# Will this change to a Trainium2 kernel pass its check?

The kernel runs 4 model parts in a row (lintf, samvit, mingru, tinystar) on the 8 cores of one Trainium2 chip. It is written with Tile and Bass and kept as a source tree under src/, which a build step joins into one file. The check builds it, runs it in the instruction-level simulator with the race detector on, and compares the outputs with a reference. The source before the change passes.

## The change

~~~diff
--- a/src/common/stream.py
+++ b/src/common/stream.py
@@ -1,5 +1,7 @@
+from src.common.isa import F32
 from src.common.lanes import Mark
 RING = 24
+IN_FLIGHT = 1_100_000
 class Batch:
     def __init__(self, name, loads, queue="sync"):
         self.name, self.loads, self.queue = name, loads, queue
@@ -10,7 +12,7 @@
         self.order, self.issued = [], 0
         self.begin()
     def begin(self):
-        self.count, self.live, self.done = [0] * RING, {}, []
+        self.count, self.live, self.done, self.flying = [0] * RING, {}, [], []
     def add(self, batches):
         self.order += batches
     def add_first(self, batches):
@@ -32,15 +34,27 @@
         if self.count[slot]:
             engine.wait_ge(self.ring[slot], self.count[slot])
         for dst, src in batch.loads:
+            self.count[slot] += 16
+            if batch.queue == "sync":
+                self.make_room(size_of(dst), Mark(self.ring[slot], self.count[slot]))
             engine.dma_start(out=dst, in_=src).then_inc(self.ring[slot], 16)
-        self.count[slot] += 16 * len(batch.loads)
         mark = self.live[batch.name] = Mark(self.ring[slot], self.count[slot])
         self.done += [(mark, dst) for dst, _ in batch.loads]
         return mark
+    def make_room(self, size, mark):
+        while self.flying and sum(n for n, _ in self.flying) + size > IN_FLIGHT:
+            _, oldest = self.flying.pop(0)
+            self.nc.sync.wait_ge(oldest.sem, oldest.count)
+        self.flying.append((size, mark))
     def mark(self, *names):
         return [self.live.get(n) for n in names]
     def finish(self, done):
         for mark, ap in self.done:
             t = ap.tensor
             done.setdefault((mark.sem, mark.count), []).append(t[tuple(slice(None) for _ in t.shape)])
+def size_of(ap):
+    n = 4 if ap.dtype == F32 else 2
+    for k in ap.shape:
+        n *= k
+    return n
 
--- a/src/common/vectors.py
+++ b/src/common/vectors.py
@@ -9,6 +9,8 @@
     if joined:
         return [src[0:512, :].rearrange("(p k) n -> p k n", k=4), src[512:768, :].rearrange("(p k) n -> p k n", k=2)]
     return src.rearrange("(p k) n -> p k n", p=128)
+def pieces(tile, src, first, last, step):
+    return [(tile[:, k : k + step, :], src[:, k : k + step, :]) for k in range(first, last, step)]
 def wide_loads(vectors, stack):
     return [(stack[i : i + 1, : v.shape[0]], v.rearrange("(a n) -> a n", a=1)) for i, v in enumerate(vectors)]
 def tall_loads(vectors, stack):
--- a/src/lintf/loads.py
+++ b/src/lintf/loads.py
@@ -1,5 +1,5 @@
 from src.common.stream import Batch
-from src.common.vectors import tall_loads, tiled, wide_loads
+from src.common.vectors import pieces, tall_loads, tiled, wide_loads
 from src.lintf import config as C
 def batches(p):
     i, t = (lambda n: p.ins["lintf_" + n]), p.t
@@ -18,6 +18,6 @@
     ups = [Batch(f"l.up{k}", [(t("l.up")[:, k, :], up[:, k, :])]) for k in range(4)]
     vec = wide_loads([i(n) for n in C.WIDE_M], t("l.wide_m")) + tall_loads([i("b_mup")], t("l.tall"))
     out += [ups[0], Batch("l.vec", vec), Batch("l.rows2", rows[3:]), *ups[1:]]
-    out += [Batch(f"l.down{c}", [(t("l.down")[:, 8 * c : 8 * c + 8, :], down[:, 8 * c : 8 * c + 8, :])]) for c in range(2)]
+    out += [Batch(f"l.down{c}", pieces(t("l.down"), down, 8 * c, 8 * c + 8, 4)) for c in range(2)]
     return out
 
--- a/src/mingru/loads.py
+++ b/src/mingru/loads.py
@@ -1,9 +1,10 @@
 from src.common.stream import Batch
-from src.common.vectors import tall_loads, tiled
+from src.common.vectors import pieces, tall_loads, tiled
 from src.mingru import config as C
 def batches(p):
     i, t = (lambda n: p.ins["mingru_" + n]), p.t
-    plain = lambda name, src: Batch("m." + name, [(t("m." + name), i(src).rearrange("(k p) n -> p k n", p=128))])
+    plain = lambda name, src: Batch("m." + name, pieces(t("m." + name), i(src).rearrange("(k p) n -> p k n", p=128), 0, i(src).shape[0] // 128, 4))
+    split = lambda name, src: Batch("m." + name, pieces(t("m." + name), tiled(i(src)), 0, 4, 1))
     w = lambda name, src: Batch("m." + name, [(t("m." + name), tiled(i(src)))])
     row = lambda n: i(n).rearrange("(a n) -> a n", a=1)
     small = Batch("m.vec", tall_loads([i("b_u"), i("b_f")], t("m.vec")) + [
@@ -12,5 +13,5 @@
         (t("m.gm"), row("g_m").to_broadcast([C.ROWS, C.WIDTH])),
     ])
     own = [small, w("wf", "w_f"), w("wu", "w_u"), w("wy", "w_y"), plain("wo", "w_o")]
-    return own, [w("gate", "w_mgate"), w("up", "w_mup"), plain("down", "w_mdown")]
+    return own, [split("gate", "w_mgate"), split("up", "w_mup"), plain("down", "w_mdown")]
 
--- a/src/samvit/loads.py
+++ b/src/samvit/loads.py
@@ -1,6 +1,6 @@
 from concourse import bass
 from src.common.stream import Batch
-from src.common.vectors import tall_loads, tiled, wide_loads
+from src.common.vectors import pieces, tall_loads, tiled, wide_loads
 from src.samvit import config as C
 def batches(p, core):
     i, t = (lambda n: p.ins["samvit_" + n]), p.t
@@ -18,9 +18,9 @@
         w("wv", "w_v"),
         Batch("s.own", [(t("s.own"), pick(half))]),
         Batch("s.far", [(t("s.far"), pick(1 - half))]),
-        *[Batch(f"s.up{c}", [(t("s.up")[:, 2 * c : 2 * c + 2, :], up[:, 2 * c : 2 * c + 2, :])]) for c in range(3)],
+        *[Batch(f"s.up{c}", pieces(t("s.up"), up, 2 * c, 2 * c + 2, 1)) for c in range(3)],
     ]
     return first, [
-        *[Batch(f"s.down{c}", [(t("s.down")[:, 6 * c : 6 * c + 6, :], down[:, 6 * c : 6 * c + 6, :])]) for c in range(2)],
+        *[Batch(f"s.down{c}", pieces(t("s.down"), down, 6 * c, 6 * c + 6, 2)) for c in range(2)],
     ]
 
~~~

## Review

The diff changes Batch issue in src/common/stream.py and splits several weight loads into pieces. How does the unchanged src/common/stream.py wait on ring slots, count increments and hand out marks?

~~~text
$ cat -n src/common/stream.py | sed -n '1,60p'
1	from src.common.lanes import Mark
2	RING = 24
3	class Batch:
4	    def __init__(self, name, loads, queue="sync"):
5	        self.name, self.loads, self.queue = name, loads, queue
6	class Stream:
7	    def __init__(self, program):
8	        self.nc = program.nc
9	        self.ring = [program.tc.alloc_semaphore(f"load{i}") for i in range(RING)]
10	        self.order, self.issued = [], 0
11	        self.begin()
12	    def begin(self):
13	        self.count, self.live, self.done = [0] * RING, {}, []
14	    def add(self, batches):
15	        self.order += batches
16	    def add_first(self, batches):
17	        self.order[:0] = batches
18	    def through(self, name, after=None):
19	        self.hold(after)
20	        while True:
21	            batch = self.order.pop(0)
22	            self.issue(batch)
23	            if batch.name == name:
24	                return
25	    def hold(self, mark):
26	        if mark is not None:
27	            self.nc.sync.wait_ge(mark.sem, mark.count)
28	    def issue(self, batch):
29	        slot = self.issued % RING
30	        self.issued += 1
31	        engine = getattr(self.nc, batch.queue)
32	        if self.count[slot]:
33	            engine.wait_ge(self.ring[slot], self.count[slot])
34	        for dst, src in batch.loads:
35	            engine.dma_start(out=dst, in_=src).then_inc(self.ring[slot], 16)
36	        self.count[slot] += 16 * len(batch.loads)
37	        mark = self.live[batch.name] = Mark(self.ring[slot], self.count[slot])
38	        self.done += [(mark, dst) for dst, _ in batch.loads]
39	        return mark
40	    def mark(self, *names):
41	        return [self.live.get(n) for n in names]
42	    def finish(self, done):
43	        for mark, ap in self.done:
44	            t = ap.tensor
45	            done.setdefault((mark.sem, mark.count), []).append(t[tuple(slice(None) for _ in t.shape)])
~~~

Before the change Stream.issue waits only on the ring slot's full count (lines 32-33), and marks carry the whole batch's count (line 37). Hazards the change could open: make_room waiting on a part count that sibling pieces can reach; sync blocking; pieces missing rows; count resets. The names that the changed lines rely on need their definitions. Where do F32 and the tiles m.down, m.gate, m.up, m.wo, s.up, s.down, l.down get set in src?

~~~text
$ grep -rnE 'F32 =|"(m\.(down|gate|up|wo)|s\.(up|down)|l\.(down|up))"|w_m?(down|gate|up|o)\b' src
src/main.py:5:    for n in ("w_q", "w_k", "w_v", "w_up"):
src/main.py:9:    spec["samvit_pos_bias"] = spec["samvit_w_down"] = ("core_a", None)
src/main.py:13:    spec["tinystar_w_up"], spec["tinystar_b_up"], spec["tinystar_w_down"] = (None, ALL), (ALL,), (ALL, None)
src/tinystar/loads.py:41:    return *own, first, [plain("wo", "w_o"), Batch("t.up", [(t("t.up"), tiled(i("w_up")))]), plain("down", "w_down")]
src/samvit/mlp.py:47:    hid = up_gelu(p, t("s.hid"), t("s.h2T"), t("s.up"), t("s.cols"), C.BIAS_UP, (0, 1, 6, 7), h2, [p.stream.mark("s.up0", "s.up1", "s.up2")] * 3)
src/samvit/mlp.py:50:        steps += [(t("s.hid")[:, j, :], t("s.down")[:, j, C.COLS[c]], hid[j], p.stream.mark(f"s.down{j // 6}")) for j in range(12)]
src/samvit/plan.py:18:        ("s.up", (128, 6, 1536), BF16),
src/samvit/plan.py:19:        ("s.down", (128, 12, 768), BF16),
src/samvit/loads.py:9:    halves = i("w_o").rearrange("(a k p) n -> a p k n", a=2, p=128)
src/samvit/loads.py:11:    up, down = tiled(i("w_up")), i("w_down").rearrange("(k p) n -> p k n", p=128)
src/samvit/loads.py:21:        *[Batch(f"s.up{c}", [(t("s.up")[:, 2 * c : 2 * c + 2, :], up[:, 2 * c : 2 * c + 2, :])]) for c in range(3)],
src/samvit/loads.py:24:        *[Batch(f"s.down{c}", [(t("s.down")[:, 6 * c : 6 * c + 6, :], down[:, 6 * c : 6 * c + 6, :])]) for c in range(2)],
src/schedule.py:71:            p.stream.through("m.gate", after=halves.here)
src/schedule.py:76:            p.stream.through("m.up", after=pieces.here)
src/schedule.py:81:            p.stream.through("m.down", after=trail.here)
src/common/isa.py:2:F32 = mybir.dt.float32
src/mingru/mlp.py:25:    x1 = onto(p, 0, turned_product(p, p.bank[2], t("m.wo"), steps, rows, 4, trail.there), 2)
src/mingru/mlp.py:35:        for b, w in ((gb, t("m.gate")), (ub, t("m.up"))):
src/mingru/mlp.py:38:                m = chain(p, p.bank[b].ap[:, n * rows : n * rows + rows], [(w[:, k, j * 128 : j * 128 + 128], t("m.h2T")[:, k, :]) for k in range(4)], [h2, p.stream.mark("m.gate", "m.up"), p.bank[b].free])
src/mingru/mlp.py:43:    steps = [(j, t("m.hid")[:, j, :], hid[j // 4], p.stream.mark("m.down")) for j in range(12)]
src/mingru/mlp.py:44:    m = onto(p, 1, turned_product(p, p.bank[0], t("m.down"), steps, rows, 4), 0, xn)
src/mingru/plan.py:18:        ("m.wo", (128, 8, 512), BF16),
src/mingru/plan.py:21:        ("m.gate", (128, 4, 1536), BF16),
src/mingru/plan.py:22:        ("m.up", (128, 4, 1536), BF16),
src/mingru/plan.py:23:        ("m.down", (128, 12, 512), BF16),
src/mingru/loads.py:14:    own = [small, w("wf", "w_f"), w("wu", "w_u"), w("wy", "w_y"), plain("wo", "w_o")]
src/mingru/loads.py:15:    return own, [w("gate", "w_mgate"), w("up", "w_mup"), plain("down", "w_mdown")]
src/lintf/mlp.py:31:    hid = up_gelu(p, t("l.hid"), t("l.h2T"), t("l.up"), t("l.cols"), C.BIAS_UP, (0, 1, 2, 3), h2, [p.stream.mark("l.up0", "l.up1", "l.up2", "l.up3")] * 4)
src/lintf/mlp.py:32:    steps = [(t("l.hid")[:, j, :], t("l.down")[:, j, :], hid[j], p.stream.mark(f"l.down{j // 8}")) for j in range(16)]
src/lintf/plan.py:17:        ("l.up", (128, 4, 2048), BF16),
src/lintf/plan.py:18:        ("l.down", (128, 16, 512), BF16),
src/lintf/loads.py:15:        w("wo", "w_o"),
src/lintf/loads.py:17:    up, down = tiled(i("w_mup")), i("w_mdown").rearrange("(k p) n -> p k n", p=128)
src/lintf/loads.py:18:    ups = [Batch(f"l.up{k}", [(t("l.up")[:, k, :], up[:, k, :])]) for k in range(4)]
src/lintf/loads.py:21:    out += [Batch(f"l.down{c}", [(t("l.down")[:, 8 * c : 8 * c + 8, :], down[:, 8 * c : 8 * c + 8, :])]) for c in range(2)]
~~~

The race detector's rule for a wait that several increments can meet decides the part-count hazard. Which lines of docs/ speak of waits on partial DMA counts on a shared semaphore?

~~~text
$ grep -rnE 'SemaphoreRace|semaphore race|same semaphore|partial(ly)? (count|sum)|race detector|intermediate (value|count)' docs
(library or docs, not printed)
~~~

The grep in docs pointed to docs/trainium-docs/engines/05-dma-engines.md line 152, on two DMAs in flight that share one semaphore. What does that passage say around lines 140-165 about a partial wait?

~~~text
$ cat -n docs/trainium-docs/engines/05-dma-engines.md | sed -n '138,166p'
(library or docs, not printed)
~~~

Docs page 05-dma-engines.md, lines 147-152, says a transfer is spread over at most 16 engines that complete separately (on HWDGE the issuing sequencer adds the increments of the engines left out), so with two transfers in flight on one semaphore, early increments of the later one can help to meet the earlier one's count. For the count resets: where do sections begin and end, and who calls begin and finish, in src/common?

~~~text
$ grep -rnE 'begin\(|finish\(|def section|tile_critical|\.issue\(|sem_clear|alloc_semaphore|flying|Mark\(' src
src/common/stream.py:9:        self.ring = [program.tc.alloc_semaphore(f"load{i}") for i in range(RING)]
src/common/stream.py:11:        self.begin()
src/common/stream.py:12:    def begin(self):
src/common/stream.py:22:            self.issue(batch)
src/common/stream.py:37:        mark = self.live[batch.name] = Mark(self.ring[slot], self.count[slot])
src/common/stream.py:42:    def finish(self, done):
src/common/lanes.py:9:        return lambda *args, **how: self.lane.issue(op, False, args, how)
src/common/lanes.py:14:        self.begin()
src/common/lanes.py:15:    def begin(self):
src/common/lanes.py:36:        return Mark(self.sem, self.count)
src/common/lanes.py:38:        return lambda *args, **how: self.issue(op, True, args, how)
src/common/exchange.py:11:    return [p.tc.alloc_semaphore(f"{name}_{end}", fresh=True) for end in ("in", "out")]
src/common/exchange.py:14:    return Sent(Mark(sent, m), Mark(arrived, n))
src/common/program.py:15:        self.lanes = {k: Lane(k, e, tc.alloc_semaphore("lane_" + k)) for k, e in engines.items()}
src/common/program.py:25:    def section(self, name):
src/common/program.py:28:        with self.tc.tile_critical(name=name, done=done):
src/common/program.py:30:                lane.begin()
src/common/program.py:33:            self.stream.begin()
src/common/program.py:36:            self.stream.finish(done)
src/common/program.py:46:    def finish(self, ap, mark):
~~~

The grep over all of src shows sections made in src/common/program.py lines 25-36, with stream.begin at 33 and stream.finish at 36. What happens at those lines to counts and loads between sections?

~~~text
$ cat -n src/common/program.py | sed -n '1,60p'
1	from contextlib import contextmanager
2	from src.common.arena import Arena
3	from src.common.lanes import EPOCH, Lane
4	from src.common.stream import Stream
5	class Bank:
6	    def __init__(self, ap):
7	        self.ap, self.free = ap, None
8	class Program:
9	    def __init__(self, tc, ins, outs, plan, stack):
10	        self.tc, self.nc = tc, tc.nc
11	        nc = tc.nc
12	        self.ins = {k: v[tuple(slice(None) for _ in v.shape)] for k, v in ins.items()}
13	        self.outs = [v[:, :] for v in outs]
14	        engines = dict(pe=nc.tensor, act=nc.scalar, dve=nc.vector, pool=nc.gpsimd)
15	        self.lanes = {k: Lane(k, e, tc.alloc_semaphore("lane_" + k)) for k, e in engines.items()}
16	        self.pe, self.act, self.dve, self.pool = (self.lanes[k] for k in engines)
17	        self.arena = Arena(tc, plan, stack)
18	        self.pairs = self.arena.pairs
19	        self.bank = [Bank(self.pairs[i // 2][:, i % 2, :]) for i in range(8)]
20	        self.stream = Stream(self)
21	        self.entered = False
22	    def t(self, name):
23	        return self.arena.ap(name)
24	    @contextmanager
25	    def section(self, name):
26	        done = {}
27	        EPOCH[0] += 1
28	        with self.tc.tile_critical(name=name, done=done):
29	            for lane in self.lanes.values():
30	                lane.begin()
31	            for bank in self.bank:
32	                bank.free = None
33	            self.stream.begin()
34	            self.finished, self.foreign = {}, []
35	            yield
36	            self.stream.finish(done)
37	            for sem, count, ap in self.foreign:
38	                done.setdefault((sem, count), []).append(whole(ap))
39	            for lane in self.lanes.values():
40	                assert lane.covered, f"{name}: the last instructions of {lane.name} raise nothing"
41	                if lane.count:
42	                    late = [whole(a) for n, a in lane.touched.items() if n not in self.finished]
43	                    done.setdefault((lane.sem, lane.count), []).extend(late)
44	            for tensor, mark in self.finished.values():
45	                done.setdefault((mark.sem, mark.count), []).append(tensor)
46	    def finish(self, ap, mark):
47	        self.finished[ap.tensor.name] = (whole(ap), mark)
48	def whole(ap):
49	    t = ap.tensor
50	    return t[tuple(slice(None) for _ in t.shape)]
~~~

program.py lines 28-36 show tile_critical opening each section, with counts emptied at 33 and loads handed to Tile at 36; they do not show the clearing, which stays open. What batches and queues does src/lintf/loads.py issue before the first split, l.down0?

~~~text
$ cat -n src/lintf/loads.py | sed -n '1,30p'
1	from src.common.stream import Batch
2	from src.common.vectors import tall_loads, tiled, wide_loads
3	from src.lintf import config as C
4	def batches(p):
5	    i, t = (lambda n: p.ins["lintf_" + n]), p.t
6	    w = lambda name, src: Batch("l." + name, [(t("l." + name), tiled(i(src)))])
7	    rows = wide_loads([i(n) for n in C.ROWS], t("l.rows"))
8	    out = [
9	        Batch("l.x", [(t("l.x"), i("x"))]),
10	        Batch("l.wide_a", wide_loads([i(n) for n in C.WIDE_A], t("l.wide_a")), "scalar"),
11	        Batch("l.rows", rows[:3], "scalar"),
12	        w("wk", "w_k"),
13	        w("wv", "w_v"),
14	        w("wq", "w_q"),
15	        w("wo", "w_o"),
16	    ]
17	    up, down = tiled(i("w_mup")), i("w_mdown").rearrange("(k p) n -> p k n", p=128)
18	    ups = [Batch(f"l.up{k}", [(t("l.up")[:, k, :], up[:, k, :])]) for k in range(4)]
19	    vec = wide_loads([i(n) for n in C.WIDE_M], t("l.wide_m")) + tall_loads([i("b_mup")], t("l.tall"))
20	    out += [ups[0], Batch("l.vec", vec), Batch("l.rows2", rows[3:]), *ups[1:]]
21	    out += [Batch(f"l.down{c}", [(t("l.down")[:, 8 * c : 8 * c + 8, :], down[:, 8 * c : 8 * c + 8, :])]) for c in range(2)]
22	    return out
~~~

The loads.py lines 15-21 show l.up3 then l.down0 and l.down1 on sync, so l.down1's first piece can pop l.down0's first piece. Whether the detector objects to that wait, which guards no read, is open. Which lines of the programming-model pages speak of waits while another increment of the semaphore is in flight?

~~~text
$ grep -rnE '(wait|increment|inc).{0,160}(in flight|unordered|not ordered|race|raises|reject)|(in flight|race).{0,160}(wait_ge|then_inc|increment)' docs/trainium-docs/programming-models
(library or docs, not printed)
~~~

The grep pointed to docs/trainium-docs/programming-models/02-tile.md lines 135-180, the section on critical sections. What do those lines demand of semaphores in a body: waits on part counts and clearing between sections?

~~~text
$ cat -n docs/trainium-docs/programming-models/02-tile.md | sed -n '128,182p'
(library or docs, not printed)
~~~

Line 157 of 02-tile.md says that for a listed semaphore Tile raises the body's own wait_ge by the count at entry; lines 157 and 168 do not speak of part-count waits. Whether the detector refuses such waits stays open. Which lines of lib speak of the detector rejecting signals or increments?

~~~text
$ grep -rnE 'race detector.{0,120}(reject|refus|report|raise|flag|sees|accept|count|sem)|(reject|report|raise|flag)[a-z]* .{0,60}(increment|semaphore).{0,60}(order|race|flight)' lib/concourse
(library or docs, not printed)
~~~

The grep pointed to one place, lib/concourse/kernels/custom_comms/integration.py line 438. What condition does it name for the detector to reject a signal on a semaphore?

~~~text
$ cat -n lib/concourse/kernels/custom_comms/integration.py | sed -n '428,446p'
(library or docs, not printed)
~~~

Integration.py lines 436-439 speak of the next signal on the semaphores of a barrier between cores, not of waits on DMA counts, so they settle nothing here. A second hazard: whether the split pieces cover the old views depends on tiled and on the load helpers. What views do src/common/vectors.py lines 1-22 build?

~~~text
$ cat -n src/common/vectors.py | sed -n '1,24p'
1	from src.common.isa import BF16
2	def every(step, k, start=0):
3	    return slice(start + k, start + 128 * step, step)
4	FOUR = [every(4, k) for k in range(4)]
5	SIX = [every(6, k) for k in range(6)]
6	JOINED = FOUR + [every(2, k, 512) for k in range(2)]
7	REPEATED = FOUR + [every(2, k) for k in range(2)]
8	def tiled(src, joined=False):
9	    if joined:
10	        return [src[0:512, :].rearrange("(p k) n -> p k n", k=4), src[512:768, :].rearrange("(p k) n -> p k n", k=2)]
11	    return src.rearrange("(p k) n -> p k n", p=128)
12	def wide_loads(vectors, stack):
13	    return [(stack[i : i + 1, : v.shape[0]], v.rearrange("(a n) -> a n", a=1)) for i, v in enumerate(vectors)]
14	def tall_loads(vectors, stack):
15	    loads, at = [], 0
16	    for v in vectors:
17	        n = v.shape[0] // 128
18	        loads.append((stack[at : at + n, :], v.rearrange("(a n) -> a n", n=128)))
19	        at += n
20	    assert at == stack.shape[0]
21	    return loads
22	def columns(p, cols, parts, bank, ready, lane):
23	    dst = p.bank[bank].ap.bitcast(BF16)
24	    at, todo = 0, [(stack, s) for stack, slices in parts for s in slices]
~~~

The vectors.py lines keep the old views. The detector's rule for part-count waits stays open and is weighed. What does the check report for waits that sibling transfers of one batch can meet?

## Verdict

1. The change splits weight loads into pieces that share their batch's ring semaphore, and make_room lets sync wait on the mark of the oldest single transfer when the queued bytes plus the next transfer exceed 1,100,000.
2. Before, stream.py line 33 waited only on the slot's full count, line 37 gave consumers a mark at that count, and line 33 kept a second batch off the slot until the first was complete.
3. Now an l.down piece is 128 x 4 x 512 x 2 = 524,288 bytes (lintf/plan.py 18). Two pieces of l.down0 total 1,048,576; the first piece of l.down1 exceeds the limit, so sync waits for 16 of l.down0's slot while both pieces, 32 in all, are issued.
4. Page 05-dma-engines.md line 152: with two transfers in flight on one semaphore, early increments of the second can fill the count of the first, so 16 can be met by a mixture of both transfers. Nothing orders the second transfer's increments behind the wait.
5. Closed: piece ranges cover the tile shapes (plan lines, vectors.py 11); clearing between sections (02-tile.md 157: for a listed semaphore, the body's own wait_ge is raised by the entry count; stream.finish lists the marks). Deadlock is unlikely, because the waits that make_room adds are for transfers that sync issued earlier.
6. Consumers still wait for the full count, so no data race follows. Open: the detector's rule is not printed; it likely rejects this wait even though it guards no read. Semaphore race weighs most.

Forecast: semaphore race.

## The check

~~~text
tile_stack_lintf_samvit_mingru_tinystar.py: 46 modules, 1575 lines
E   concourse.bass_interp.WorkerRaceCondition: Worker process crashed during simulation: 1 (exit code 1), 2 (exit code 1), 3 (exit code 1), 4 (exit code 1), 5 (exit code 1), 6 (exit code 1), 7 (exit code 1), 8 (exit code 1)
E   Worker 1 raised bass_rust.SemaphoreRace: SP (I-317) waits for semaphore $113 load8 >= 16, which can be met by SP (I-162) (incremented it to 16) and also by SP (I-168) (incremented it to 112): on hardware the wait may pass after either.
E   (The other workers' errors are in this exception's `raised`, and on stderr.)
1 failed
~~~

## Finding the cause

The run reports SP waiting for load8 >= 16, which I-162 and I-168 (16 and 112) both meet; 112 is 7 transfers. Which batches run on a queue other than sync?

~~~text
$ grep -rnE '"(scalar|gpsimd|act|vector|tensor)"|queue' src
src/tinystar/plan.py:30:    *pack("act", 2048, (A, S), [
src/samvit/plan.py:22:    *pack("act", 0, (A, M), [
src/samvit/plan.py:27:    *pack("act", 4096, (A, M), [
src/samvit/plan.py:37:    *pack("act", 11392, (A, M), [
src/common/arena.py:11:    "act": 22528,
src/common/stream.py:6:    def __init__(self, name, loads, queue="sync"):
src/common/stream.py:7:        self.name, self.loads, self.queue = name, loads, queue
src/common/stream.py:33:        engine = getattr(self.nc, batch.queue)
src/common/stream.py:38:            if batch.queue == "sync":
src/common/lanes.py:27:            tensor = getattr(a, "tensor", None)
src/mingru/plan.py:25:    *pack("act", 0, (A, T), [("m.y1", (64, 768), BF16)]),
src/mingru/plan.py:26:    *pack("act", 2048, (A, M), [
src/mingru/plan.py:32:    *pack("act", 5120, (A, M), [
src/mingru/plan.py:40:    *pack("act", 12288, (A, T), [
src/lintf/plan.py:20:    *pack("act", 0, (A, M), [
src/lintf/loads.py:10:        Batch("l.wide_a", wide_loads([i(n) for n in C.WIDE_A], t("l.wide_a")), "scalar"),
src/lintf/loads.py:11:        Batch("l.rows", rows[:3], "scalar"),
~~~

The grep shows only src/lintf/loads.py lines 10-11 name another queue, scalar; other batches default to sync. What are the exact changed lines of stream.py, and where is the count raised relative to make_room?

~~~text
$ cat -n src/common/stream.py | sed -n '12,62p'
12	        self.order, self.issued = [], 0
13	        self.begin()
14	    def begin(self):
15	        self.count, self.live, self.done, self.flying = [0] * RING, {}, [], []
16	    def add(self, batches):
17	        self.order += batches
18	    def add_first(self, batches):
19	        self.order[:0] = batches
20	    def through(self, name, after=None):
21	        self.hold(after)
22	        while True:
23	            batch = self.order.pop(0)
24	            self.issue(batch)
25	            if batch.name == name:
26	                return
27	    def hold(self, mark):
28	        if mark is not None:
29	            self.nc.sync.wait_ge(mark.sem, mark.count)
30	    def issue(self, batch):
31	        slot = self.issued % RING
32	        self.issued += 1
33	        engine = getattr(self.nc, batch.queue)
34	        if self.count[slot]:
35	            engine.wait_ge(self.ring[slot], self.count[slot])
36	        for dst, src in batch.loads:
37	            self.count[slot] += 16
38	            if batch.queue == "sync":
39	                self.make_room(size_of(dst), Mark(self.ring[slot], self.count[slot]))
40	            engine.dma_start(out=dst, in_=src).then_inc(self.ring[slot], 16)
41	        mark = self.live[batch.name] = Mark(self.ring[slot], self.count[slot])
42	        self.done += [(mark, dst) for dst, _ in batch.loads]
43	        return mark
44	    def make_room(self, size, mark):
45	        while self.flying and sum(n for n, _ in self.flying) + size > IN_FLIGHT:
46	            _, oldest = self.flying.pop(0)
47	            self.nc.sync.wait_ge(oldest.sem, oldest.count)
48	        self.flying.append((size, mark))
49	    def mark(self, *names):
50	        return [self.live.get(n) for n in names]
51	    def finish(self, done):
52	        for mark, ap in self.done:
53	            t = ap.tensor
54	            done.setdefault((mark.sem, mark.count), []).append(t[tuple(slice(None) for _ in t.shape)])
55	def size_of(ap):
56	    n = 4 if ap.dtype == F32 else 2
57	    for k in ap.shape:
58	        n *= k
59	    return n
~~~

The message says load8, the ninth slot; the ninth batch issued is s.vec if the first seven sync and scalar batches and l.up0 precede it. How many vectors do the configs give, so that seven transfers are confirmed?

~~~text
$ grep -rnE '^(WIDE|TALL|ROWS)\b' src/samvit/config.py
7:WIDE, TALL = ("g_a", "b_a", "g_m", "b_m"), ("b_q", "b_k", "b_up")
8:ROWS = ("b_o", "b_down", "b_v")
~~~

The lines show count raised at 37 ahead of make_room at 39, and a wait at 47 on one transfer; samvit/config.py lines 7-8 give 4 + 3 = 7 transfers in s.vec, matching 112. Does waiting on every transfer already issued in the oldest slot cure the report?

SemaphoreRace names SP (I-317) waiting for load8 >= 16, which I-162 and I-168 can both meet, the latter at 112. The ninth batch, slot 8, is s.vec with 4 + 3 = 7 transfers (samvit/config.py 7), so 7 x 16 = 112. All seven are issued on sync before make_room pops the first. Line 39 of stream.py stores a mark per transfer, and line 47 waits for 16 while the siblings' increments are unordered with it. Before, waits used the batch's full count only (lines 35 and 41). The cure waits for the count of every transfer issued so far in that slot, which no part of them can reach, and drops that slot's entries. The cap on bytes in flight and the pieces stay.

~~~diff
--- a/src/common/stream.py
+++ b/src/common/stream.py
@@ -34,18 +34,19 @@
         if self.count[slot]:
             engine.wait_ge(self.ring[slot], self.count[slot])
         for dst, src in batch.loads:
+            if batch.queue == "sync":
+                self.make_room(size_of(dst), slot)
+            engine.dma_start(out=dst, in_=src).then_inc(self.ring[slot], 16)
             self.count[slot] += 16
-            if batch.queue == "sync":
-                self.make_room(size_of(dst), Mark(self.ring[slot], self.count[slot]))
-            engine.dma_start(out=dst, in_=src).then_inc(self.ring[slot], 16)
         mark = self.live[batch.name] = Mark(self.ring[slot], self.count[slot])
         self.done += [(mark, dst) for dst, _ in batch.loads]
         return mark
-    def make_room(self, size, mark):
+    def make_room(self, size, slot):
         while self.flying and sum(n for n, _ in self.flying) + size > IN_FLIGHT:
-            _, oldest = self.flying.pop(0)
-            self.nc.sync.wait_ge(oldest.sem, oldest.count)
-        self.flying.append((size, mark))
+            oldest = self.flying[0][1]
+            self.nc.sync.wait_ge(self.ring[oldest], self.count[oldest])
+            self.flying = [(n, s) for n, s in self.flying if s != oldest]
+        self.flying.append((size, slot))
     def mark(self, *names):
         return [self.live.get(n) for n in names]
     def finish(self, done):
~~~

The check likely passes. Each throttle wait then stands for all transfers issued so far in its slot, on the same engine, and later pieces of that slot are issued only behind the wait, so no other mixture of increments can meet it. Consumers still wait for full counts.

~~~text
tile_stack_lintf_samvit_mingru_tinystar.py: 46 modules, 1576 lines
Relative error of output 0 in the simulator: 2.730e-03
Relative error of output 1 in the simulator: 4.127e-03
Relative error of output 2 in the simulator: 5.179e-03
Relative error of output 3 in the simulator: 6.184e-03
1 passed
~~~

The fix was run again with one part left out at a time (lines of the changed kernel):
- src/common/stream.py:37: needed; without it: E   concourse._compat.FailWithoutRetryException: tile_critical(done=...) section critical_109_lintf (traced at src/common/program.py:28): no instruction of the body reads or writes timed_kernel/s.hank
- src/common/stream.py:38: needed; without it: E   TypeError: list indices must be integers or slices, not common_lanes__Mark
- src/common/stream.py:44: needed; without it: E   NameError: name 'slot' is not defined
- src/common/stream.py:46: needed; without it: E   NameError: name 'mark' is not defined

## Why

In src/common/stream.py, make_room kept a mark per sync transfer and, when the next transfer would exceed the byte limit, made sync wait on the oldest mark. The run raised SemaphoreRace: SP waits for load8 >= 16, which I-162 (to 16) and I-168 (to 112) can both meet. 112 is seven transfers, which matches s.vec, 4 + 3 vectors by src/samvit/config.py, a batch that the diff does not split. Whether the split batches would also be reported, the runs do not isolate. Waiting for all transfers issued so far in the oldest slot passed, with the splits kept.

In these runs, a ring wait for one transfer's count failed where later transfers on its semaphore had been issued without first waiting for that count, and ring waits whose count left out no such transfer held.

Read before the verdict: src/common/stream.py:1-60, docs/trainium-docs/engines/05-dma-engines.md:138-166, src/common/program.py:1-60, src/lintf/loads.py:1-30, docs/trainium-docs/programming-models/02-tile.md:128-182, lib/concourse/kernels/custom_comms/integration.py:428-446, src/common/vectors.py:1-24.
